# Will this change to a Trainium2 kernel pass its check?

The kernel runs 3 model parts in a row (f5, fnetb, gmlpl) on the 8 cores of one Trainium2 chip. It is written with Tile and Bass and kept as a source tree under src/, which a build step joins into one file. The check builds it, runs it in the instruction-level simulator with the race detector on, and compares the outputs with a reference. The source before the change passes.

## The change

~~~diff
--- a/src/common/split.py
+++ b/src/common/split.py
@@ -47,12 +47,12 @@
             last.append(self.free[i])
         return last
     def partial(self, s, parts, zT, w, width, tokens):
-        half = width // 2
-        s.need("pe", *tokens)
+        half, tokens = width // 2, [None] * (3 - len(tokens)) + tokens
         for q in range(2):
             for n in range(2):
                 ps, i = self.bank(s)
                 for c in range(3):
+                    s.need("pe", tokens[c])
                     mm = packed.full(self.nc, ps[:, 0:half], zT[:, c, 128 * q:128 * q + 128], w(c, half * n, half), c == 0, c == 2)
                 engine = ("dve", "act")[n]
                 s.need(engine, s.mark("pe", mm))
--- a/src/f5/layer.py
+++ b/src/f5/layer.py
@@ -88,7 +88,7 @@
     def spread(group, which, name, bank):
         gates[group.name].append(modulation.spread(env, rest, group, which, name, bank))
     warm(env, 7, 6)
-    late = block.run(env, C.LATE, got["late"], w["own_late"], gates["late"], columns, w, (0, 1, 2, 3, 3, 7), 2, 6,
+    late = block.run(env, C.LATE, got["late"], w["own_late"], gates["late"], columns, w, (0, 1, 2, 3, 3, 7), 2, 4,
                      lambda: spread(C.LATE, 5, "gate_f", 5))
     early = block.run(env, C.EARLY, got["early"], w["own_early"], gates["early"], columns, w, (4, 5, 6, 6, 6, 0), 4, 3)
     next(late)
--- a/src/fnetb/mixing.py
+++ b/src/fnetb/mixing.py
@@ -3,17 +3,28 @@
 from src.common.warm import warm
 from src.fnetb import config as C
 HALVES = ((0, 1, 2, 6, 7, 8), (3, 4, 5, 9, 10, 11))
-def products(env, sub, every, tiles, own):
-    nc, w, ident = env.nc, env.w, env.consts.ident
-    uT, ps = env.sb(f"uT{sub}", [128, 6, 128]), [env.ps(f"u_ps{sub}{i}", i, (128, 3, 128)) for i in range(2)]
-    out, ready = env.ps(f"y_ps{sub}", 2), []
-    with Section(env, f"mixing{sub}", [uT, *ps, out, w["ct"], w["cd"], w["sd"], own, *tiles, "ident"]) as s:
+def begin(env, sub, every, tile):
+    ps, ct = [env.ps(f"u_ps{sub}{i}", i, (128, 3, 128)) for i in range(2)], env.w["ct"]
+    with Section(env, f"mixing{sub}_1", [*ps, ct, tile]) as s:
         for half in range(2):
             for j in range(3):
                 f = 128 * (3 * half + j)
-                for slot in range(4):
+                for slot in (2, 3):
+                    mm = env.nc.tensor.matmul(ps[half][:, j, :], every(slot)[:, f:f + 128], ct[:, slot].rearrange("p h i -> p (h i)"), start=j == 0 and slot == 2, stop=False)
+        s.mark("pe", mm)
+    return ps
+def products(env, sub, every, tiles, own, begun=None):
+    nc, w, ident = env.nc, env.w, env.consts.ident
+    uT, ps = env.sb(f"uT{sub}", [128, 6, 128]), begun or [env.ps(f"u_ps{sub}{i}", i, (128, 3, 128)) for i in range(2)]
+    out, ready = env.ps(f"y_ps{sub}", 2), []
+    with Section(env, f"mixing{sub}", [uT, *ps, out, w["ct"], w["cd"], w["sd"], own, *(tiles[1:] if begun else tiles), "ident"]) as s:
+        for half in range(2):
+            for j in range(3):
+                f = 128 * (3 * half + j)
+                slots = (0, 1) if begun else (2, 3, 0, 1)
+                for slot in slots:
                     angles = w["ct"][:, slot].rearrange("p h i -> p (h i)")
-                    mm = nc.tensor.matmul(ps[half][:, j, :], every(slot)[:, f:f + 128], angles, start=slot == 0, stop=slot == 3)
+                    mm = nc.tensor.matmul(ps[half][:, j, :], every(slot)[:, f:f + 128], angles, start=slot == 2, stop=slot == 1 and (j == 2 or not begun))
             engine, copy = (("act", nc.scalar.copy), ("dve", nc.vector.tensor_copy))[half]
             s.need(engine, s.mark("pe", mm))
             ready.append(s.mark(engine, copy(uT[:, 3 * half:3 * half + 3, :], ps[half][:])))
@@ -25,8 +36,8 @@
                                        extra=residual if half else None, opens=not half, closes=bool(half))
         s.mark("pe", mm)
     return out
-def run(env, sub, every, tiles, own):
-    ps, w = products(env, sub, every, tiles, own), env.w
+def run(env, sub, every, tiles, own, begun=None):
+    ps, w = products(env, sub, every, tiles, own, begun), env.w
     norm = norms.Norm(env, f"ln_a{sub}", 2, C.EPS, 3, 6, 2)
     norm.measure(ps[:, 0:C.W])
     norm.root()
--- a/src/gmlpl/config.py
+++ b/src/gmlpl/config.py
@@ -11,14 +11,14 @@
 WEIGHTS = [WSIDE, WGATE, WOUT]
 BUFFERS = {"h_all": ([128, 2, INPUT], BF), "side_got": ([96, 128], F32), **{f"gm_gotq{q}": ([128, D], BF) for q in range(2)}, **{f"y2_all{h}": ([128, 2, D // 2], BF) for h in range(2)}}
 PLAN = [
-    ("wpos", 1024, "f5_mod", "gm_mix"), ("wposT", 1024, "f5_ffn", "gm_mix"), ("bpos", 512, "f5_mod", "gm_mix"),
+    ("wpos", 1024, "f5_mod", "gm_mix"), ("wposT", 1024, "f5_ffn", "gm_out"), ("bpos", 512, "f5_mod", "gm_mix"),
     ("gm_gain", 32, "fn0_ffn", "gm_in"), ("gm_bias", 32, "fn0_ffn", "gm_in"), ("side_b", 1536, "fn1_ffn", "gm_in"),
     ("gate_b", 32, "fn1_ffn", "gm_mix"), ("wside_m", 4608, "f5_early", "gm_in"), ("wgate_m", 4608, "fn1_ffn", "gm_in"), ("g_s", 768, "fn1_ffn", "gm_mix"),
     ("b_s", 768, "fn1_ffn", "gm_mix"), ("h_rows", 1536, "fn1_ffn", "gm_in"),
     ("h_all", 3072, "fn1_mix", "gm_in"), ("gm_xT", 3072, "gm_in", "gm_in"), ("side", 1536, "gm_in", "gm_mix"),
     ("side_st", 64, "gm_in", "gm_mix"), ("side_row", 512, "gm_in", "gm_mix"), ("side_got", 512, "fn1_mix", "gm_mix"),
     ("side_ev", 384, "gm_in", "gm_mix"), ("side_mv", 32, "gm_in", "gm_mix"), ("side_rs", 32, "gm_in", "gm_mix"), ("side_tmp", 1536, "gm_mix", "gm_mix"),
-    ("side_n", 1536, "gm_mix", "gm_mix"), ("gateT", 1536, "gm_in", "gm_mix"), ("zT", 1536, "gm_mix", "gm_out"),
+    ("side_n", 1536, "gm_mix", "gm_out"), ("gateT", 1536, "gm_in", "gm_out"), ("zT", 1536, "gm_mix", "gm_out"),
     *((f"gm2_part{_q}", 2048, "gm_out", "gm_out") for _q in range(2)), *((f"gm_gotq{_q}", 2048, "fn1_mix", "gm_out") for _q in range(2)), ("y2", 2048, "gm_out", "gm_out"),
     ("y2_all0", 2048, "fn1_mix", "end"), ("y2_all1", 2048, "fn1_mix", "end"),
 ] + norms.plan("ln_in", 4, "fn1_ffn", "gm_in")
--- a/src/gmlpl/layer.py
+++ b/src/gmlpl/layer.py
@@ -23,8 +23,8 @@
         b.inner(s, gateT, lambda k, col, width: wgate[:, k, col:col + width], 6, folded.columns, [])
     yield
     env.enter("gm_mix")
-    zT = spatial.run(env, side, got, gateT, *w["pos"], w["g_s"], w["b_s"])
-    got = leave.send(env, ex, zT, w["gm_out"][0])
+    norm, mixed = spatial.run(env, side, got, *w["pos"], w["g_s"], w["b_s"])
+    got = leave.send(env, ex, norm, mixed, w["pos"][0], gateT, w["gm_out"][0])
     yield
     leave.finish(env, ex, got, w["gm_out"][1], y1)
 
--- a/src/gmlpl/leave.py
+++ b/src/gmlpl/leave.py
@@ -1,12 +1,13 @@
 from src.common import split
 from src.common.section import Section
-from src.gmlpl import config as C
+from src.gmlpl import config as C, spatial
 from src.gmlpl.enter import residual
-def send(env, ex, zT, wout):
+def send(env, ex, norm, mixed, wposT, gateT, wout):
     b, parts = split.Split(env, "gm2", 0, (0, 1, 2, 6)), split.parts_of(env, "gm2", C.D)
+    zT = env.sb("zT", [128, 3, C.T])
     b.open_banks()
-    with Section(env, "leave", [zT, wout]) as s:
-        b.partial(s, parts, zT, wout, C.D, [])
+    with Section(env, "leave", [zT, norm, *mixed, wposT, gateT, wout]) as s:
+        b.partial(s, parts, zT, wout, C.D, spatial.gated(env, s, zT, norm, mixed, wposT, gateT))
     return ex.scatter_parts("gm_got", parts)
 def finish(env, ex, got, bout, y1):
     banks = [env.ps(f"y2_ps{i}", 3 + i) for i in range(2)]
--- a/src/gmlpl/spatial.py
+++ b/src/gmlpl/spatial.py
@@ -31,7 +31,7 @@
         b.free[i] = s.mark("dve", nc.vector.tensor_copy(row[:], ps[0:12, 0:128]))
         s.ready(b.free[i], row)
     return side, row
-def run(env, side, got, gateT, wposT, bpos, g_s, b_s):
+def run(env, side, got, wposT, bpos, g_s, b_s):
     nc, k = env.nc, env.consts
     mixed = [env.ps(f"mixed_ps{c}", 3 + c) for c in range(3)]
     for c, ps in enumerate(mixed):
@@ -54,10 +54,13 @@
         nc.vector.scalar_tensor_tensor(tmp[:, q, :], side[:, q, :], mv[:, q, 0:1], g_s[:], ALU.subtract, ALU.mult)
     for q in range(2):
         nc.vector.tensor_scalar(norm[:, q, :], tmp[:, q, :], root[:, q:q + 1], None, ALU.mult)
-    zT = env.sb("zT", [128, 3, C.T])
+    return norm, mixed
+def gated(env, s, zT, norm, mixed, wposT, gateT):
+    tokens = []
     for c, ps in enumerate(mixed):
         for q in range(2):
-            nc.tensor.matmul(ps[:, 0:C.T], norm[:, q, 128 * c:128 * c + 128], wposT[:, q, :], start=False, stop=q == 1)
-        nc.vector.tensor_tensor(zT[:, c, :], ps[:, 0:C.T], gateT[:, c, :], ALU.mult)
-    return zT
+            mm = env.nc.tensor.matmul(ps[:, 0:C.T], norm[:, q, 128 * c:128 * c + 128], wposT[:, q, :], start=False, stop=q == 1)
+        s.need("dve", s.mark("pe", mm))
+        tokens.append(s.mark("dve", env.nc.vector.tensor_tensor(zT[:, c, :], ps[:, 0:C.T], gateT[:, c, :], ALU.mult)))
+    return tokens
 
--- a/src/schedule.py
+++ b/src/schedule.py
@@ -32,11 +32,12 @@
                 early = run_to_end(early)
                 env.w["folded"] = gmlpl_tables.Folded(env, 1)
                 env.w["folded"].fold("side", env.w["gm_side"][0])
-                warm(env, 7)
+                begun = mixing.begin(env, 1, x[0], x[1][0])
+                warm(env, 6)
             with round_of(env, {**f5_config.REST_BUFFERS, **fnetb_config.LAST_BUFFERS, **gmlpl_config.BUFFERS}) as ex:
                 fnetb.resume(env, x[1], "fn1_mix")
                 f5.store_late(env, every)
-                tail(env, ex, mixing.run(env, 1, *x), late, early)
+                tail(env, ex, mixing.run(env, 1, *x, begun), late, early)
 def tail(env, ex, x1, late, early):
     env.enter("fn1_ffn")
     hot, cold = fnetb.last(env, ex, 1, x1, (0, 1, 2, 3, 4)), fnetb.last(env, ex, 0, x1, (5, 6, 0, 1, 5))
~~~

## Review

The change moves tiles' life spans in src/gmlpl/config.py, splits the mixing matmuls into two sections, and replaces the one wait for all tokens in src/common/split.py with a wait per column block. What do the tokens, banks and waits in Split look like before the change?

~~~text
$ cat -n src/common/split.py | sed -n '1,80p'
1	from src.common import packed
2	from src.common.env import ACT, BF
3	from src.common.section import Section
4	from src.common.warm import fill
5	T = 256
6	class Split:
7	    def __init__(self, env, tag, n_blocks, banks):
8	        self.env, self.nc, self.tag, self.n_blocks, self.banks = env, env.nc, tag, n_blocks, banks
9	        self.xT = env.sb(f"{tag}_xT", [128, n_blocks, 2, 128]) if n_blocks else None
10	    def open_banks(self, n=4):
11	        self.ps = [self.env.ps(f"{self.tag}_ps{i}", bank) for i, bank in enumerate(self.banks[:n])]
12	        self.free, self.used = [None] * n, 0
13	    def bank(self, s):
14	        i = self.used % len(self.ps)
15	        self.used += 1
16	        s.touch(self.ps[i])
17	        s.need("pe", self.free[i])
18	        return self.ps[i], i
19	    def turn(self, s, every):
20	        tokens, at = [], 0
21	        for part, engine in enumerate(("dve", "act", "dve")):
22	            n = -(-(self.n_blocks - at) // (3 - part))
23	            ps, i = self.bank(s)
24	            view = ps[:].bitcast(BF)[:, 0:n * 256].rearrange("p (k q t) -> p k q t", k=n, q=2)
25	            for k in range(n):
26	                for q in range(2):
27	                    lo = 128 * (at + k)
28	                    mm = self.nc.tensor.transpose(view[:, k, q, :], every[:, q, lo:lo + 128], self.env.consts.ident[:])
29	            s.need(engine, s.mark("pe", mm))
30	            copy = self.nc.scalar.copy if engine == "act" else self.nc.vector.tensor_copy
31	            self.free[i] = s.mark(engine, copy(self.xT[:, at:at + n], view))
32	            tokens.append(self.free[i])
33	            at += n
34	        return tokens
35	    def inner(self, s, out, w, n_k, bias, tokens, which=range(3), busy=0):
36	        last = []
37	        for c in which:
38	            ps, i = self.bank(s)
39	            if c == which[0]:
40	                fill(self.env, busy, ps)
41	            for k in range(n_k):
42	                if k % 2 == 0:
43	                    s.need("pe", tokens[min(3 * k // n_k, 2)] if tokens else None)
44	                mm = self.nc.tensor.matmul(ps[:, 0:T], w(k, 128 * c, 128), self.xT[:, k].rearrange("p q t -> p (q t)"), start=k == 0, stop=k == n_k - 1)
45	            s.need("act", s.mark("pe", mm))
46	            self.free[i] = s.mark("act", self.nc.scalar.activation(out[:, c, :], ps[:, 0:T], ACT.Gelu_apprx_tanh, bias=bias[:, c:c + 1]))
47	            last.append(self.free[i])
48	        return last
49	    def partial(self, s, parts, zT, w, width, tokens):
50	        half = width // 2
51	        s.need("pe", *tokens)
52	        for q in range(2):
53	            for n in range(2):
54	                ps, i = self.bank(s)
55	                for c in range(3):
56	                    mm = packed.full(self.nc, ps[:, 0:half], zT[:, c, 128 * q:128 * q + 128], w(c, half * n, half), c == 0, c == 2)
57	                engine = ("dve", "act")[n]
58	                s.need(engine, s.mark("pe", mm))
59	                copy = self.nc.scalar.copy if n else self.nc.vector.tensor_copy
60	                self.free[i] = s.mark(engine, copy(parts[q][:, half * n:half * n + half], ps[:, 0:half]))
61	                s.ready(self.free[i], parts[q])
62	def block_in_steps(env, tag, every, wup, bup, wdown, width, banks):
63	    b = Split(env, tag, 6, banks)
64	    hidT, parts = env.sb(f"{tag}_hidT", [128, 3, T]), parts_of(env, tag, width)
65	    b.open_banks()
66	    with Section(env, f"{tag}_0", [b.xT, hidT, every, wup, bup, "ident", "zeros"]) as s:
67	        b.inner(s, hidT, wup, 6, bup, b.turn(s, every), range(2), busy=3)
68	    yield
69	    b.open_banks()
70	    with Section(env, f"{tag}_1", [b.xT, hidT, wup, bup, wdown]) as s:
71	        b.partial(s, parts, hidT, wdown, width, b.inner(s, hidT, wup, 6, bup, [], range(2, 3)))
72	    return parts
73	def parts_of(env, tag, width):
74	    return [env.sb(f"{tag}_part{q}", [128, width]) for q in range(2)]
75	def block(env, tag, every, wup, bup, wdown, width, banks):
76	    b = Split(env, tag, 6, banks)
77	    hidT, parts = env.sb(f"{tag}_hidT", [128, 3, T]), parts_of(env, tag, width)
78	    b.open_banks()
79	    with Section(env, tag, [b.xT, hidT, every, wup, bup, wdown, "ident", "zeros"]) as s:
80	        tokens = b.turn(s, every)
~~~

The change adds Section use around half-finished PSUM accumulations. What does Section do with its list of tiles, and how do need, mark and ready order accesses?

~~~text
$ cat -n src/common/section.py | sed -n '1,80p'
1	from src.common.stream import Blocks, Row
2	SETS = 3
3	class Section:
4	    def __init__(self, env, name, tiles):
5	        self.env, self.nc, self.name, self.tiles = env, env.nc, name, []
6	        for tile in tiles:
7	            self.touch(tile)
8	        if not hasattr(env, "section_sems"):
9	            env.section_sems = [{e: env.tc.alloc_semaphore(f"sec{i}_{e}") for e in ("pe", "act", "dve")} for i in range(SETS)]
10	            env.sections = 0
11	        self.sems = env.section_sems[env.sections % SETS]
12	        env.sections += 1
13	        self.engines = {"pe": env.nc.tensor, "act": env.nc.scalar, "dve": env.nc.vector}
14	        self.marked = dict.fromkeys(self.sems, 0)
15	        self.seen = {e: dict.fromkeys(self.sems, 0) for e in self.sems}
16	        self.done = {}
17	    def __enter__(self):
18	        self.guard = self.env.tc.tile_critical(name=self.name, done=self.done)
19	        self.guard.__enter__()
20	        return self
21	    def __exit__(self, *error):
22	        for engine, n in self.marked.items():
23	            if n and not error[0]:
24	                self.done.setdefault((self.sems[engine], n), []).extend(t[:] for t in self.tiles)
25	        return self.guard.__exit__(*error)
26	    def touch(self, used):
27	        if isinstance(used, str):
28	            used = [getattr(self.env.consts, used)]
29	        elif isinstance(used, Row):
30	            used = [used.tile, self.env.consts.ones]
31	        elif isinstance(used, Blocks):
32	            used = used.tiles
33	        else:
34	            used = [used]
35	        self.tiles += [tile for tile in used if all(tile is not t for t in self.tiles)]
36	    def mark(self, engine, instruction):
37	        instruction.then_inc(self.sems[engine], 1)
38	        self.marked[engine] += 1
39	        return engine, self.marked[engine]
40	    def need(self, engine, *tokens):
41	        latest = {}
42	        for token in tokens:
43	            if token is not None:
44	                latest[token[0]] = max(latest.get(token[0], 0), token[1])
45	        for source, value in latest.items():
46	            if self.seen[engine][source] < value:
47	                self.engines[engine].wait_ge(self.sems[source], value)
48	                self.seen[engine][source] = value
49	    def last(self, engine):
50	        return engine, self.marked[engine]
51	    def ready(self, token, *tiles):
52	        tiles = [t for tile in tiles for t in (tile.tiles if isinstance(tile, Blocks) else [tile])]
53	        self.done.setdefault((self.sems[token[0]], token[1]), []).extend(t[:] for t in tiles)
~~~

The change adds mixing.begin in src/schedule.py at the end of the first round, ahead of the second. In which order do the pieces of the schedule run around that line?

~~~text
$ cat -n src/schedule.py | sed -n '1,70p'
1	from src.common import consts
2	from src.common.arena import Arena
3	from src.common.env import Env
4	from src.common.exchange import round_of
5	from src.common.order import run as run_to_end
6	from src.common.stream import Stream
7	from src.common.warm import warm
8	from src.f5 import config as f5_config, layer as f5
9	from src.fnetb import config as fnetb_config, layer as fnetb, mixing, tables as fnetb_tables
10	from src.gmlpl import config as gmlpl_config, layer as gmlpl, tables as gmlpl_tables
11	STAGES = ["start", "x0", "x1", "f5_mod", "f5_front", "f5_qkv", "f5_att", "f5_sent", "f5_out", "f5_norm", "f5_ffn",
12	          "fn0_mix", "fn0_ffn", "fn0_rest", "f5_early", "fn1_mix", "fn1_ffn", "fn1_early", "gm_in", "gm_mix", "gm_out", "end"]
13	LIMIT = 212800
14	def run(tc, ins, outs):
15	    plan = consts.PLAN + f5_config.PLAN + fnetb_config.PLAN + gmlpl_config.PLAN
16	    with tc.sbuf_pool(name="sbuf", bufs=1) as sbuf, tc.psum_pool(name="psum", bufs=1) as psum:
17	        env = Env(tc, ins, outs, Arena(sbuf, psum, plan, STAGES, LIMIT))
18	        env.stream = Stream(env)
19	        biases, norms = {**f5.BIASES, **fnetb.BIASES, **gmlpl.BIASES}, {**fnetb.NORM_ROWS, **gmlpl.NORM_ROWS}
20	        rows = [("f5_mod", name, lambda env, n=name: env.stream.row(n, env.ins[biases[n]])) for name in biases]
21	        rows += [("f5_qkv", f"row_{name}", lambda env, n=name: env.stream.row(n, env.ins[norms[n]])) for name in norms]
22	        late = [("f5_front", "late consts", lambda env: env.consts.late(env))]
23	        env.loads = f5.HEAD + f5.loads(rows, fnetb.EARLY_LOADS + gmlpl.EARLY_LOADS) + late + fnetb.LOADS + gmlpl.LOADS
24	        with tc.manual_schedule():
25	            with round_of(env, {**f5_config.BUFFERS, **fnetb_config.FIRST_BUFFERS}) as ex:
26	                env.consts = consts.Consts(env, lambda: env.enter("start"))
27	                env.enter("x0")
28	                every, late, early = f5.run(env, ex)
29	                fillers = (lambda: (next(early), fnetb_tables.affine(env, 0, "b", (2, 3)),
30	                                    fnetb_tables.affine(env, 1, "a", (2, 3)), warm(env, 12)), lambda: env.enter("f5_early"))
31	                x = fnetb.first(env, ex, lambda s: every[:, s, :], [every], late, fillers)
32	                early = run_to_end(early)
33	                env.w["folded"] = gmlpl_tables.Folded(env, 1)
34	                env.w["folded"].fold("side", env.w["gm_side"][0])
35	                warm(env, 7)
36	            with round_of(env, {**f5_config.REST_BUFFERS, **fnetb_config.LAST_BUFFERS, **gmlpl_config.BUFFERS}) as ex:
37	                fnetb.resume(env, x[1], "fn1_mix")
38	                f5.store_late(env, every)
39	                tail(env, ex, mixing.run(env, 1, *x), late, early)
40	def tail(env, ex, x1, late, early):
41	    env.enter("fn1_ffn")
42	    hot, cold = fnetb.last(env, ex, 1, x1, (0, 1, 2, 3, 4)), fnetb.last(env, ex, 0, x1, (5, 6, 0, 1, 5))
43	    next(hot)
44	    next(cold)
45	    warm(env, 8)
46	    fnetb_tables.affine(env, 1, "b", (3, 4))
47	    gmlpl_tables.norms(env, (5, 6))
48	    env.w["folded"].fold("gate", env.w["gm_gate"][0])
49	    env.w["folded"].side_bias(*env.w["gm_side"], 3)
50	    warm(env, 4)
51	    env.w["folded"].gate_bias(*env.w["gm_gate"], 4)
52	    warm(env, 5)
53	    next(hot)
54	    next(cold)
55	    y1 = next(hot)
56	    gm = gmlpl.run(env, ex, y1)
57	    next(gm)
58	    next(cold)
59	    warm(env, 13, 4)
60	    f5.send_rest(ex, late, early)
61	    next(gm)
62	    next(hot, None)
63	    next(gm)
64	    f5.store_rest(env, ex)
65	    next(gm)
66	    next(cold)
67	    next(cold, None)
68	    warm(env, 5)
69	    for g in (1, 0):
70	        fnetb.store_set(env, ex, g)
~~~

split.py showed that partial waited for all tokens at once and now would wait per c. Section.done lists completion by semaphore and count, over three sets of semaphores in turn. What do x's members hold, and which tile serves slots 2 and 3?

~~~text
$ cat -n src/fnetb/layer.py | sed -n '1,80p'
1	from src.common.order import run as run_to_end
2	from src.fnetb import config as C, ffn, mixing, tables
3	BIASES = {"bup0": "fnetb_b_m0up", "bdown0": "fnetb_b_m0down", "bup1": "fnetb_b_m1up", "bdown1": "fnetb_b_m1down"}
4	NORM_ROWS = {f"{kind}{norm}{sub}": f"fnetb_{kind}_{norm}{sub}" for sub in range(2) for norm in "ab" for kind in "gb"}
5	EARLY_LOADS = [("f5_mod", "ct_rows", tables.load_token_rows)]
6	LOADS = [
7	    *C.COS_D.entries("fnetb_cos_d"), *C.SIN_D.entries("fnetb_sin_d"),
8	    *C.WUP[0].entries("fnetb_w_m0up"), *C.WDOWN[0].entries("fnetb_w_m0down"),
9	    *C.WUP[1].entries("fnetb_w_m1up"), *C.WDOWN[1].entries("fnetb_w_m1down"),
10	]
11	def resume(env, tiles, stage):
12	    landed = env.sb("landed", [1, 8])
13	    env.stream.hold(env.nc.scalar.copy(landed[:], tiles[-1][0:1, 0, 0:8]))
14	    env.enter(stage)
15	def first(env, ex, every, tiles, own, meanwhile):
16	    resume(env, tiles, "fn0_mix")
17	    x1 = mixing.run(env, 0, every, tiles, own)
18	    env.enter("fn0_ffn")
19	    env.x_next = env.sb("x_next", [64, C.D])
20	    one, two = ffn.run(env, ex, 0, 1, x1, (0, 1, 2, 3, 4), keep_warm=11, before=2), ffn.run(env, ex, 0, 0, x1, (5, 6, 0, 1, 5), keep_warm=4, before=2)
21	    next(one)
22	    next(two)
23	    meanwhile[0]()
24	    resume(env, [ex["m0_all1"]], "fn0_rest")
25	    for stage in (one, two):
26	        next(stage)
27	    got = {1: next(one), 0: next(two)}
28	    meanwhile[1]()
29	    return lambda s: got[s // 2][:, s % 2, :], list(got.values()), env.x_next
30	def last(env, ex, g, x1, banks):
31	    return ffn.run(env, ex, 1, g, x1, banks, in_steps=g == 0, keep_warm=7 * g, before=2 * g, wait=7 * g)
32	def end(stage):
33	    run_to_end(stage)
34	def store_set(env, ex, g):
35	    ffn.store(env, ex, g)
~~~

fnetb/layer.py line 29 puts got[1], the pair for slots 2 and 3, first in the list, so x[1][0] is the tile that begin reads. The lines of schedule.py did not show how memory is placed. How does the arena place tiles by stage, and what does it do with PSUM banks?

~~~text
$ cat -n src/common/arena.py | sed -n '1,80p'
1	import random
2	from concourse import mybir
3	ALIGN = 32
4	BANK = 2048
5	SEEDS = 60
6	def haste(placed, at, size, a, b):
7	    cost = 0
8	    for lo, hi, x, y in placed:
9	        if lo < at + size and at < hi:
10	            gap = a - y if y < a else x - b
11	            cost += {1: 8, 2: 3, 3: 1}.get(gap, 0)
12	    return cost
13	def fit(plan, stages, order, limit):
14	    placed, out, total = [], {}, 0
15	    for i in order:
16	        name, size, first, last = plan[i]
17	        a, b = stages.index(first), stages.index(last)
18	        size, at = -(-size // ALIGN) * ALIGN, 0
19	        for lo, hi, x, y in sorted(placed):
20	            if x <= b and a <= y and lo < at + size and at < hi:
21	                at = hi
22	        if at + size > limit:
23	            return None
24	        total += haste(placed, at, size, a, b)
25	        placed.append((at, at + size, a, b))
26	        out[name] = at
27	    return total, out
28	def solve(plan, stages, limit):
29	    assert len({e[0] for e in plan}) == len(plan), "two entries share a name"
30	    assert all(stages.index(a) <= stages.index(b) for _, _, a, b in plan), "an entry ends before it starts"
31	    fits = []
32	    for seed in range(SEEDS):
33	        rnd = random.Random(seed)
34	        weight = [e[1] * (1 + (0.5 * rnd.random() if seed else 0)) for e in plan]
35	        fits.append(fit(plan, stages, sorted(range(len(plan)), key=lambda i: -weight[i]), limit))
36	    fits = [f for f in fits if f]
37	    assert fits, f"no fit within {limit}; bytes per stage: {peaks(plan, stages)}"
38	    return min(fits, key=lambda f: f[0])[1]
39	def peaks(plan, stages):
40	    return {s: sum(size for _, size, a, b in plan if stages.index(a) <= i <= stages.index(b)) for i, s in enumerate(stages)}
41	class Arena:
42	    def __init__(self, sbuf, psum, plan, stages, limit):
43	        self.sbuf, self.psum = sbuf, psum
44	        self.offsets = solve(plan, stages, limit)
45	        self.sizes = {name: size for name, size, _, _ in plan}
46	    def tile(self, name, shape, dtype):
47	        words = 1
48	        for n in shape[1:]:
49	            words *= n
50	        size = words * mybir.dt.size(dtype)
51	        assert size <= self.sizes[name], f"{name}: {size} bytes, {self.sizes[name]} planned"
52	        return self.sbuf.tile(shape, dtype, name=name, offset=self.offsets[name])
53	    def bank(self, name, first, shape=(128, 512), dtype=mybir.dt.float32):
54	        return self.psum.tile(list(shape), dtype, name=name, offset=first * BANK)
~~~

arena.py showed that the sizes and spans in the plan decide the SBUF offsets, while a PSUM tile takes the bank it is given. Section relies on tile_critical with a done map. Where do the docs speak of tile_critical, and of accumulation and the start flag?

~~~text
$ grep -rnE 'tile_critical|pending_zero|zero_region|start_flag|accumulat' docs
(library or docs, not printed)
~~~

The docs search pointed to the has_written bit in docs/trainium-docs/engines/01-tensor-engine.md line 35. How far does a start clear it?

~~~text
$ grep -rnE 'has_written|start=True|start flag' docs/trainium-docs/memories
(library or docs, not printed)
~~~

The first search of docs pointed to docs/trainium-docs/programming-models/02-tile.md lines 118 to 140 for tile_critical. What does done order?

~~~text
$ cat -n docs/trainium-docs/programming-models/02-tile.md | sed -n '112,180p'
(library or docs, not printed)
~~~

A start clears the has_written bits of its whole bank in the quadrants it writes, so one start per bank in begin fits three column groups. docs/trainium-docs/memories/02-psum.md lines 156 to 173 hold the group rules. Would the simulator's group check accept joining columns and a stop only at j 2?

~~~text
$ cat -n docs/trainium-docs/memories/02-psum.md | sed -n '154,173p'
(library or docs, not printed)
~~~

The simulator's rule in 02-psum.md that a bank and quadrant holds one open group at a time is met by one start and one stop per bank. 02-tile.md showed that with done= Tile keeps count of a listed semaphore across sections until the context closes. Until which stage do ct, the m0_all buffers and uT1 live, and what is live in gm_out?

~~~text
$ cat -n src/fnetb/config.py | sed -n '1,70p'
1	from src.common import norms
2	from src.common.cores import EIGHT
3	from src.common.env import BF
4	from src.common.stream import Blocks
5	T, D, HID, MINE = 512, 768, 3072, 384
6	EPS = 1e-6
7	ROWS, G, W = 64, 2, 384
8	SHARDS = {}
9	for _s in range(2):
10	    SHARDS |= {f"fnetb_w_m{_s}up": (None, EIGHT), f"fnetb_b_m{_s}up": (EIGHT,), f"fnetb_w_m{_s}down": (EIGHT, None)}
11	COS_D = Blocks("cd", 6, D, 3, "f5_out", "fn1_mix")
12	SIN_D = Blocks("sd", 6, D, 3, "f5_out", "fn1_mix")
13	WUP = [Blocks(f"wup{s}", 6, MINE, 6, ("fn0_mix", "fn0_rest")[s], ("f5_early", "gm_mix")[s]) for s in range(2)]
14	WDOWN = [Blocks(f"wdown{s}", 3, D, 3, ("fn0_mix", "fn1_mix")[s], ("f5_early", "gm_mix")[s]) for s in range(2)]
15	WEIGHTS = [COS_D, SIN_D, *WUP, *WDOWN]
16	GATHERED = [128, 2, D], BF
17	FIRST_BUFFERS = {f"{name}{g}": GATHERED for g in (1, 0) for name in ("m0_all", "x1_all")}
18	LAST_BUFFERS = {f"{name}{g}": GATHERED for g in (1, 0) for name in ("m1_all", "y1_all")}
19	FIRST_BUFFERS |= {f"m0_got{g}q{q}": ([128, D], BF) for g in (1, 0) for q in range(2)}
20	LAST_BUFFERS |= {f"m1_got{g}q{q}": ([128, D], BF) for g in (1, 0) for q in range(2)}
21	PLAN = [
22	    ("ct_rows", 1024, "f5_mod", "f5_ffn"), ("st_rows", 1024, "f5_mod", "f5_ffn"), ("ct", 1024, "f5_out", "fn1_mix"), ("landed", 32, "fn0_mix", "fn1_mix"),
23	    ("bup_c0", 32, "f5_ffn", "f5_early"), ("bup_c1", 32, "f5_ffn", "gm_mix"),
24	    ("x_next", 1536, "fn0_ffn", "fn1_mix"),
25	]
26	for _s, _m, _end in ((0, "fn0_mix", "f5_early"), (1, "fn1_mix", "gm_mix")):
27	    PLAN += [(f"uT{_s}", 1536, _m, _m), (f"fn_tmp{_s}", 1536, _m, _m), (f"m_rows{_s}", 1536, _m, _end), (f"m_out{_s}", 768, _m, _m)] + norms.plan(f"ln_a{_s}", G, _m, _m)
28	    PLAN += [(f"{_k}_a{_s}", 768, ("f5_ffn", "fn0_ffn")[_s], _m) for _k in "gb"] + [(f"{_k}_b{_s}", 384, ("fn0_ffn", "fn1_ffn")[_s], _end) for _k in "gb"]
29	    for _g in (1, 0):
30	        _a, _b = (("fn0_ffn", "f5_early"), ("fn1_ffn", "gm_mix" if _g == 0 else "fn1_ffn"))[_s]
31	        _first = "start" if _s == 0 else "fn1_mix"
32	        _t = f"fn{_s}{_g}"
33	        PLAN += [(f"m{_s}_all{_g}", 3072, _first, _b), *((f"m{_s}_got{_g}q{_q}", 1536, _first, _b) for _q in range(2)), (f"{_t}_xT", 3072, _a, _b),
34	                 (f"{_t}_hidT", 1536, _a, _b), *((f"{_t}_part{_q}", 1536, _a, _b) for _q in range(2)), (f"{_t}_tmp", 768, _a, _b)]
35	        PLAN += norms.plan(f"ln_b{_s}{_g}", 4, _a, _b)
36	for _g in range(2):
37	    PLAN += [(f"x1_all{_g}", 3072, "start", "fn1_mix"), (f"fn0{_g}_out", 384, "fn0_ffn", "f5_early"), (f"fn1{_g}_out", 384, "fn1_ffn", "end"), (f"y1_rows{_g}", 1536, "fn1_ffn", "end"), (f"y1_all{_g}", 3072, "fn1_mix", "end")]
38	for _w in WEIGHTS:
39	    PLAN += _w.plan()
~~~

x1_all and ct live to fn1_mix. Line 49 of split.py takes tokens that the change indexes by c, and the mixing accumulators now stay open on banks 0 and 1. Who calls partial, which places tie up a bank, and what is the default bank of warm?

~~~text
$ grep -rnE 'partial\(|\.ps\(|BANK|Section\(' src
src/gmlpl/layer.py:22:    with Section(env, "gate", [b.xT, gateT, wgate, folded.columns]) as s:
src/gmlpl/tables.py:21:    ps = env.ps("wpos_ps", 6, (128, 2, 2, 128), BF)
src/gmlpl/tables.py:33:        self.env, self.nc, ps = env, env.nc, env.ps("gm_cols", bank, (128, 2, 8))
src/gmlpl/tables.py:49:        ps = self.env.ps("side_b_ps", bank, (1, C.MINE))
src/gmlpl/tables.py:57:        ps = self.env.ps("gate_b_ps", bank, (128, 3))
src/gmlpl/leave.py:8:    with Section(env, "leave", [zT, wout]) as s:
src/gmlpl/leave.py:9:        b.partial(s, parts, zT, wout, C.D, [])
src/gmlpl/leave.py:12:    banks = [env.ps(f"y2_ps{i}", 3 + i) for i in range(2)]
src/gmlpl/enter.py:9:    ps = env.ps("in_ps", 0)
src/gmlpl/spatial.py:11:    with Section(env, "side", [b.xT, every, side, st, wside, bside, "ident", "ones", "eye", "zeros"]) as s:
src/gmlpl/spatial.py:36:    mixed = [env.ps(f"mixed_ps{c}", 3 + c) for c in range(3)]
src/gmlpl/spatial.py:41:    ps = env.ps("side_back", 6, (128, 8, 2, 6))
src/common/warm.py:1:BANK = 7
src/common/warm.py:2:def warm(env, n, bank=BANK):
src/common/warm.py:4:        fill(env, n, env.ps("warm", bank))
src/common/arena.py:4:BANK = 2048
src/common/arena.py:54:        return self.psum.tile(list(shape), dtype, name=name, offset=first * BANK)
src/common/split.py:11:        self.ps = [self.env.ps(f"{self.tag}_ps{i}", bank) for i, bank in enumerate(self.banks[:n])]
src/common/split.py:49:    def partial(self, s, parts, zT, w, width, tokens):
src/common/split.py:66:    with Section(env, f"{tag}_0", [b.xT, hidT, every, wup, bup, "ident", "zeros"]) as s:
src/common/split.py:70:    with Section(env, f"{tag}_1", [b.xT, hidT, wup, bup, wdown]) as s:
src/common/split.py:71:        b.partial(s, parts, hidT, wdown, width, b.inner(s, hidT, wup, 6, bup, [], range(2, 3)))
src/common/split.py:79:    with Section(env, tag, [b.xT, hidT, every, wup, bup, wdown, "ident", "zeros"]) as s:
src/common/split.py:81:        b.partial(s, parts, hidT, wdown, width, b.inner(s, hidT, wup, 6, bup, tokens, busy=3))
src/common/stream.py:79:    t, ps, n = env.sb(name, [128, width]), env.ps(f"{name}_ps", bank), 128 // groups
src/common/stream.py:85:    t, ps = env.sb(name, [128, 3], F32), env.ps(f"{name}_ps", bank)
src/common/ffn.py:18:        self.t_ps = [env.ps(f"{tag}_t{i}", banks[i], (128, 4, 128), BF) for i in range(2)]
src/common/ffn.py:19:        self.up_ps = [env.ps(f"{tag}_u{i}", banks[2 + i]) for i in range(len(self.chunks))] if up else []
src/common/ffn.py:20:        self.down_ps = env.ps(f"{tag}_d", banks[5]) if down else None
src/common/ffn.py:71:        with Section(self.env, self.tag, tiles + ["zeros"]) as s:
src/common/ffn.py:78:        with Section(self.env, self.tag + "_up", [self.xT, self.hid, *self.t_ps, *self.up_ps, x, bup, "ident", "zeros", *uses]) as s:
src/common/ffn.py:83:        with Section(self.env, self.tag + "_down", [self.hid, self.hidT, *self.t_ps, self.down_ps, wdown, bdown, "ident"]) as s:
src/common/norms.py:14:        self.ps = self.env.ps(f"{self.tag}_ps", self.bank, (128, 6 * self.G))
src/fnetb/mixing.py:8:    uT, ps = env.sb(f"uT{sub}", [128, 6, 128]), [env.ps(f"u_ps{sub}{i}", i, (128, 3, 128)) for i in range(2)]
src/fnetb/mixing.py:9:    out, ready = env.ps(f"y_ps{sub}", 2), []
src/fnetb/mixing.py:10:    with Section(env, f"mixing{sub}", [uT, *ps, out, w["ct"], w["cd"], w["sd"], own, *tiles, "ident"]) as s:
src/fnetb/tables.py:15:    ps = env.ps("ct_ps", 7, (128, 4, 2, 64), BF)
src/fnetb/ffn.py:15:    ps = env.ps(f"{tag}_down", banks[4])
src/f5/front.py:22:    ps = env.ps("x_t", 2 + i % 2, (128, 8, 128), BF)
src/f5/rope.py:22:    ps = env.ps("cs_t", 5, (64, 6, 128), BF)
(55 lines in all)
~~~

The warm bank is 7 by default, away from banks 0 and 1. partial has three callers, with one or three tokens besides the empty list of leave.py. Most of cold's tiles end at gm_mix (fn10_out, y1_rows0 and y1_all0 last to end), yet schedule.py lines 66 and 67 step cold after the send. Which of its tiles are used there?

~~~text
$ cat -n src/fnetb/ffn.py | sed -n '1,60p'
1	from src.common import norms, packed, split
2	from src.common.warm import warm
3	from src.fnetb import config as C
4	W = C.D // 4
5	def run(env, ex, sub, g, x1, banks, in_steps=False, keep_warm=0, before=0, wait=0):
6	    nc, w = env.nc, env.w
7	    tag = f"fn{sub}{g}"
8	    every = ex.gather_rows(f"m{sub}_all{g}", x1[32 * g:32 * g + 32, :])
9	    yield
10	    block = split.block_in_steps if in_steps else split.block
11	    parts = yield from block(env, tag, every, w[f"wup{sub}"], w[f"bup_c{sub}"], w[f"wdown{sub}"], C.D, banks[0:4])
12	    got = ex.scatter_parts(f"m{sub}_got{g}", parts)
13	    yield
14	    warm(env, wait)
15	    ps = env.ps(f"{tag}_down", banks[4])
16	    own = lambda c: packed.row_picks(env.consts.ident, x1, range(32 * g, 32 * g + 32), W * c, W)
17	    split.fold(env, ps, got, C.D, w[f"bdown{sub}"], own)
18	    norm = norms.Norm(env, f"ln_b{sub}{g}", 4, C.EPS, banks[1], keep_warm, before)
19	    norm.measure(ps[:, 0:W])
20	    norm.root()
21	    tmp, out = env.fp(f"{tag}_tmp", [128, W]), env.sb(f"{tag}_out", [128, W]) if sub else None
22	    rows = None if sub else env.x_next[32 * g:32 * g + 32, :]
23	    norm.apply(ps[:, 0:W], w[f"gb{sub}"][:], w[f"bb{sub}"][:], tmp[:], out and out[:], rows)
24	    if sub == 0:
25	        yield ex.gather_rows(f"x1_all{g}", rows)
26	    else:
27	        yield out
28	        result = env.sb(f"y1_rows{g}", [32, C.D])
29	        for c in range(4):
30	            nc.scalar.copy(result[:, W * c:W * c + W], out[32 * c:32 * c + 32, :])
31	        ex.gather_rows(f"y1_all{g}", result[:])
32	def store(env, ex, g):
33	    env.nc.sync.dma_start(env.outs[1][256 * g:256 * g + 256, :].rearrange("(p q) c -> p q c", q=2), ex[f"y1_all{g}"][:])
~~~

src/fnetb/ffn.py lines 15 to 31 showed cold's fold. Does the changed kernel pass the check? The new layout of the arena stays open.

## Verdict

1. The change starts slots 2 and 3 of mixing 1 before the round closes, moves the last spatial products into section leave, and lets partial wait per c.
2. PSUM groups: a start clears the has_written bits of its whole bank in the quadrants it writes. begin issues one per bank (j 0, slot 2), products issues none and stops at slot 1, j 2, before the copy. Meanwhile warm uses bank 7, away from banks 0 and 1.
3. Input of begin: fnetb/layer.py line 29 makes x[1][0] the tile of slots 2 and 3. ct and x1_all live to fn1_mix. begin issues no need for that tile, so its arrival is left to Tile's ordering.
4. partial: three tokens map to c in order. block_in_steps gives one, so c 0 and 1 rest on Tile's wait for section _0, which lists hidT at its final act count. Bank 0 is reused there too.
5. leave: DVE waits for each marked product, PE for each zT token. Banks 3 to 5 are apart from 0, 1, 2, 6. Partial tiles open in gm_out, and side_n, gateT and wposT now last to it.
6. Weighs most, open: the new spans may change the arena's solution. Cold's fold (src/fnetb/ffn.py lines 15 to 23) uses tiles planned to gm_mix after send opened gm2_part; sharing bytes would likely make a cycle. Old spans had this exposure too, and haste penalises such neighbours. It likely passes.

Forecast: passes.

## The check

~~~text
tile_stack_f5_fnetb_gmlpl.py: 34 modules, 1727 lines
Relative error of output 0 in the simulator: 2.405e-03
Relative error of output 1 in the simulator: 4.561e-03
Relative error of output 2 in the simulator: 6.136e-03
1 passed
~~~

## What the pass rests on

The check passed with three outputs compared, so the arena's layout under the new spans did not close a cycle, which the trace left open. For column blocks of zT and hidT written in the same section, the wait of PE per block in partial is now the order between their writers and the matmuls. What does the check report without it?

In Split.partial, s.need("pe", tokens[c]) holds the matmuls of column block c, where tokens[c] is not None, until the DVE multiply that writes the block of zT or the Gelu that writes the block of hidT has incremented its semaphore. Tile does not order the instructions of a tile_critical body against each other, so this need is the order for writes made in the same section. Without it PE should reach the first partial bank of a fnetb block that goes through split.block, whose free token is an older DVE copy from turn, before ACT has written hidT. The failure should be a data race, or a read of unwritten hidT bytes.

~~~diff
--- a/src/common/split.py
+++ b/src/common/split.py
@@ -52,7 +52,6 @@
             for n in range(2):
                 ps, i = self.bank(s)
                 for c in range(3):
-                    s.need("pe", tokens[c])
                     mm = packed.full(self.nc, ps[:, 0:half], zT[:, c, 128 * q:128 * q + 128], w(c, half * n, half), c == 0, c == 2)
                 engine = ("dve", "act")[n]
                 s.need(engine, s.mark("pe", mm))
~~~

The build succeeds. The run stops in section fn01, the first block that calls partial, with a RaceCondition between an ACT write of hidT and a PE read, or an uninitialized read of fn01_hidT.

~~~text
tile_stack_f5_fnetb_gmlpl.py: 34 modules, 1726 lines
    b.partial(s, parts, hidT, wdown, width, b.inner(s, hidT, wup, 6, bup, tokens, busy=3))
    b.partial(s, parts, hidT, wdown, width, b.inner(s, hidT, wup, 6, bup, tokens, busy=3))
    b.partial(s, parts, hidT, wdown, width, b.inner(s, hidT, wup, 6, bup, tokens, busy=3))
    b.partial(s, parts, hidT, wdown, width, b.inner(s, hidT, wup, 6, bup, tokens, busy=3))
    b.partial(s, parts, hidT, wdown, width, b.inner(s, hidT, wup, 6, bup, tokens, busy=3))
    b.partial(s, parts, hidT, wdown, width, b.inner(s, hidT, wup, 6, bup, tokens, busy=3))
    b.partial(s, parts, hidT, wdown, width, b.inner(s, hidT, wup, 6, bup, tokens, busy=3))
    b.partial(s, parts, hidT, wdown, width, b.inner(s, hidT, wup, 6, bup, tokens, busy=3))
    b.partial(s, parts, hidT, wdown, width, b.inner(s, hidT, wup, 6, bup, tokens, busy=3))
    b.partial(s, parts, hidT, wdown, width, b.inner(s, hidT, wup, 6, bup, tokens, busy=3))
E   concourse.bass_interp.WorkerRaceCondition: Worker process crashed during simulation: 1 (exit code 1), 2 (exit code 1), 4 (exit code 1), 5 (exit code 1), 7 (exit code 1)
E   Worker 1 raised bass_rust.RaceCondition: Single-core race (core 0)
E   READ(fn01_hidT_1712) without proper synchronization with prior op WRITE(fn01_hidT_1712) which is Activation instruction #113, but this READ is only synchronized with Activation instructions through #112.
E   Prior Instruction I-1752 : ACT Activation wait:S[Activation_88]>=62 out=[dt.bfloat16@fn01_hidT_1712_set:[[768, 128], [1, 256]]] in=[dt.float32@fn01_ps3_1718_set:[[512, 128], [1, 256]], dt.float32@bup_c0_1446_set:[[3, 128], [1, 1]], 1, 0] func=ActivationFunctionType.Gelu_apprx_tanh  update:S[sec1_act]++1 layer=timed_kernel
E   Current Instruction I-1769 :  PE Matmult wait:S[stream6]>=64 out=[dt.float32@fn01_ps2_1717_set:[[512, 64], [1, 384]]] in=[dt.bfloat16@wdown0.0_1489_set:[[2304, 128], [1, 384]], dt.bfloat16@fn01_hidT_1712_set:[[768, 128], [1, 64]]] start_tensor_calc=True stop_tensor_calc=False tile_size=(128, 64) tile_position=(0, 0)  layer=timed_kernel
E   Prior WRITE AP: PhysicalAccessPattern(ap=[[768, 128], [1, 256]], offset=0, dtype=dt.bfloat16, dynamic_ap_info=None, memref='fn01_hidT_1712', memsetref='fn01_hidT_1712_set', shape_register=None, bass_ap=None)
E   Current READ AP: PhysicalAccessPattern(ap=[[768, 128], [1, 64]], offset=0, dtype=dt.bfloat16, dynamic_ap_info=None, memref='fn01_hidT_1712', memsetref='fn01_hidT_1712_set', shape_register=None, bass_ap=None)
E   Shadow view of prior WRITE:1246
E   Shadow view of current READ:1259
E   Prior Instruction Traceback:
E     File "test_sim_stack_f5_fnetb_gmlpl.py", line 1161, in test_tile_stack_f5_fnetb_gmlpl
E       _rtest()
E     File "test_sim_stack_f5_fnetb_gmlpl.py", line 867, in test_tile_stack_f5_fnetb_gmlpl
E       _ret = tile_stack_f5_fnetb_gmlpl_kernel(tc, ins, outs)
E     File "src/main.py:8, in tile_stack_f5_fnetb_gmlpl_kernel
E       schedule__run(tc, ins, outs)
E     File "src/schedule.py:31, in schedule__run
E       x = fnetb_layer__first(env, ex, lambda s: every[:, s, :], [every], late, fillers)
E     File "src/fnetb/layer.py:26, in fnetb_layer__first
E       next(stage)
E     File "src/fnetb/ffn.py:11, in fnetb_ffn__run
E       parts = yield from block(env, tag, every, w[f"wup{sub}"], w[f"bup_c{sub}"], w[f"wdown{sub}"], fnetb_config__D, banks[0:4])
E     File "src/common/split.py:80, in common_split__block
E       b.partial(s, parts, hidT, wdown, width, b.inner(s, hidT, wup, 6, bup, tokens, busy=3))
E     File "src/common/split.py:46, in inner
E       self.free[i] = s.mark("act", self.nc.scalar.activation(out[:, c, :], ps[:, 0:common_split__T], common_env__ACT.Gelu_apprx_tanh, bias=bias[:, c:c + 1]))
E   Current Instruction Traceback:
E     File "test_sim_stack_f5_fnetb_gmlpl.py", line 1161, in test_tile_stack_f5_fnetb_gmlpl
E       _rtest()
E     File "test_sim_stack_f5_fnetb_gmlpl.py", line 867, in test_tile_stack_f5_fnetb_gmlpl
...
E     File "src/common/packed.py:25, in common_packed__full
E       mm = nc.tensor.matmul(out[lo:lo + 64], left[:, lo:lo + 64], right, start=start, stop=stop)
E   caused by RuntimeError: in instruction I-1769: OpDebugInfo(OpDebugInfoData { op_name: None, tensorizer_id: None, filename: Some("tile_stack_f5_fnetb_gmlpl.py"), lineno: Some(367), bass_funcname: Some("common_packed__full"), kernel_name: Some("test_tile_stack_f5_fnetb_gmlpl:timed_kernel"), 
E   (The other workers' errors are in this exception's `raised`, and on stderr.)
1 failed
~~~

## Why

In src/common/split.py, the changed Split.partial makes PE wait for tokens[c], where there is one, before the matmuls that read column block c. With that line, the check passed on all three outputs. With it removed, worker 1 raised RaceCondition in fn01: a PE matmul read fn01_hidT while synchronized with Activation only through #112, and the Gelu that wrote it was #113. That run isolates the wait for hidT in fn01. It does not reach zT in section leave or the PSUM groups split between mixing.begin and products; for those, only the pass speaks. In these runs, partial held where PE waited for the token of a block written in the same section before first reading it, whether for all tokens at once or block by block, and raced in fn01 where that wait was gone.

Read before the verdict: src/common/split.py:1-80, src/common/section.py:1-80, src/schedule.py:1-70, src/fnetb/layer.py:1-80, src/common/arena.py:1-80, docs/trainium-docs/programming-models/02-tile.md:112-180, docs/trainium-docs/memories/02-psum.md:154-173, src/fnetb/config.py:1-70, src/fnetb/ffn.py:1-60.
